# Will this change to a Trainium2 kernel pass its check?

The kernel runs 3 model parts in a row (gpt2xl, stablelm, starcoder3) on the 8 cores of one Trainium2 chip. It is written with Tile and Bass and kept as a source tree under src/, which a build step joins into one file. The check builds it, runs it in the instruction-level simulator with the race detector on, and compares the outputs with a reference. The source before the change passes.

## The change

~~~diff
--- a/src/common/consts.py
+++ b/src/common/consts.py
@@ -14,8 +14,7 @@
     g.memset(m.minus_half, -0.5)
     g.memset(m.V[:, :, :, 64:65], 1.0)
     for t in m.KTr:
-        m.nc.scalar.copy(t[64:65, :, :].rearrange("p s t -> p (s t)").rearrange("p (n e) -> p n e", e=128),
-                         m.ones[64:65, :].unsqueeze(1).to_broadcast([1, 12, 128]))
+        m.nc.vector.memset(t[64:65, :, :], 1.0)
 def rows(queue, stage, vector, at, n):
     full = n // 128
     queue.dma_start(stage[at:at + full, :], vector[0:full * 128].rearrange("(r c) -> r c", c=128))
--- a/src/common/exchange.py
+++ b/src/common/exchange.py
@@ -1,3 +1,5 @@
+from concourse import mybir
+from concourse.replica_groups import get_cc_xor_peer_info
 CHIP = [list(range(8))]
 def opened(m, outs, sems=1):
     return m.tc.collective(replica_groups=CHIP, sems=sems, shared_outs=outs)
@@ -7,4 +9,16 @@
 def scatter(m, cc, slot, out, src, pattern, **sizes):
     inc = cc.remote_dma_broadcast_einops(out, src, remote_sem=cc.sems[slot], rearrange=pattern, sizes=sizes)
     cc.wait_inc(cc.sems[slot], inc, acquire=[out])
+def to_rank0(m, cc, slot, out, dst, src):
+    peers = [get_cc_xor_peer_info(rank, rank) for rank in range(8)]
+    total = sum(p.peer_dma_mask.bit_count() for p in peers[1:])
+    for arm in m.tc.SwitchCoreId([mybir.EngineType.Pool]):
+        rank = arm.logical % 8
+        if rank:
+            peer = get_cc_xor_peer_info(arm.logical, rank, node_id_4=arm.node_id_4)
+            cc.remote_dma(dst(rank), src, remote_sem=cc.sems[slot], pid=peer.peer_pid, routing_id=peer.peer_routing_id,
+                          dma_engine_mask=peer.peer_dma_mask)
+        else:
+            cc.wait_entry_barrier(synchronizes=[out])
+            cc.wait_inc(cc.sems[slot], total, acquire=[out])
 
--- a/src/common/flip.py
+++ b/src/common/flip.py
@@ -18,11 +18,12 @@
                 o[1] = o[1] or mark
     s.last(m.pe, src, m.ident)
     return out
-def scaled(m, s, flipped, dst, gains, biases, *free):
-    first, marks = flipped[0][2], {}
+def scaled(m, s, flipped, dst, gains, biases, *free, first=None):
+    first, marks = first or m.dve, {}
+    other = m.act if first is m.dve else m.dve
     for k, (ps, mark, bank) in enumerate(flipped):
         r, out = ps.shape[0], dst(k)
-        line = m.dve if bank is first else m.act
+        line = first if bank is flipped[0][2] else other
         line.wait(mark, *free)
         if line is m.dve:
             inst = m.nc.vector.tensor_scalar(out, ps, gains(k, r), biases(k, r), ALU.mult, ALU.add)
--- a/src/common/stream.py
+++ b/src/common/stream.py
@@ -5,14 +5,14 @@
         self.m, self.n = m, 0
         self.slots = [Line(m, f"load{i}", None, step=16) for i in range(RING)]
         m.lines += self.slots
-    def load(self, s, dst, parts, *after, reads=()):
-        slot = self.slots[self.n % RING]
+    def load(self, s, dst, parts, *after, reads=(), by=None):
+        slot, line = self.slots[self.n % RING], by or self.m.sp
         self.n += 1
         if slot.n:
-            self.m.sp.wait((slot, slot.n, slot.part))
-        self.m.sp.wait(*after)
+            line.wait(slot.mark())
+        line.wait(*after)
         for to, src in parts:
-            mark = slot.tick(self.m.nc.sync.dma_start(to, src))
+            mark = slot.tick(line.e.dma_start(to, src))
         s.last(slot, dst, *reads)
         return mark
 def tiled(dst, src):
--- a/src/common/tables.py
+++ b/src/common/tables.py
@@ -11,6 +11,7 @@
     m.minus_half = p("minus_half", "K", 1792, [128, 1], F32)
     m.stage2 = p("stage2", "K", 4032, [80, 128])
     m.silu_free = [(), ()]
-    for name, shape in (("y0all", [768, 1600]), ("y1all", [256, 2048]), ("y2all", [24, 3072])):
-        setattr(m, name, m.nc.dram_tensor(name, shape, BF16)[:, :])
+    m.y0all = [m.nc.dram_tensor(f"y0all{h}", [8, 48, 1600], BF16)[:, :, :] for h in range(2)]
+    m.y1all = m.nc.dram_tensor("y1all", [8, 32, 2048], BF16)[:, :, :]
+    m.y2all = m.nc.dram_tensor("y2all", [24, 3072], BF16)[:, :]
 
--- a/src/gpt2xl/exchanges.py
+++ b/src/gpt2xl/exchanges.py
@@ -13,8 +13,13 @@
 def scatter_part(m, b):
     with exchange.opened(m, [m.recv[b]]) as cc:
         exchange.scatter(m, cc, 0, m.recv[b], m.part[b], "R (S a) n -> S (R a) n")
-def gather_y0(m, half):
+def send_y0(m, half):
     lo, hi = c.HALVES[half]
-    with exchange.opened(m, [m.y0all]) as cc:
-        exchange.gather(m, cc, 0, m.y0all[384 * half:384 * half + 384, :], m.y0[lo:hi, :], "R (i a) n -> S (i R a) n", i=3)
+    with exchange.opened(m, [m.y0all[half]]) as cc:
+        exchange.to_rank0(m, cc, 0, m.y0all[half], lambda rank: m.y0all[half][rank, :, :], m.y0[lo:hi, :])
+    m.nc.sync.dma_start(m.y0all[half][0, :, :], m.y0[lo:hi, :])
+def store_y0(m, half):
+    for i in range(3):
+        at = 384 * half + 128 * i
+        m.nc.sync.dma_start(m.outs[0][at:at + 128, :].rearrange("(r a) n -> r a n", r=8), m.y0all[half][:, 16 * i:16 * i + 16, :])
 
--- a/src/gpt2xl/front.py
+++ b/src/gpt2xl/front.py
@@ -2,26 +2,27 @@
 from src.common.lines import section
 from src.gpt2xl import config as c
 from src.gpt2xl import loads, norm1, qkv, vectors
-ORDER = "C0 C1 T0 C2 V0 T1 C3 V1 T2 C4 V2 Q00 T3 C5 Q01 T4 K00 V3 K01 T5 V4 Q10 V5 Q11 K10 K11".split()
+ORDER = "C0 C1 T0 C2 V0 T1 V1 C3 T2 V2 Q00 C4 T3 Q01 C5 T4 K00 V3 K01 T5 V4 Q10 V5 Q11 K10 K11".split()
 def run(m):
     with section(m, "front") as s:
         x = [loads.x(m, s, b) for b in range(3)]
         m.pid = m.nc.sync.partition_id()
         w = {"V": loads.heads(m, s, m.wv, "w_v")}
+        x.append(loads.x(m, s, 3))
+        w["Q"] = loads.heads(m, s, m.wq, "w_q")
+        x.append(loads.x(m, s, 4))
         stage, bv = vectors.of_heads(m, s)
-        w["Q"] = loads.heads(m, s, m.wq, "w_q")
-        centred, turned, x_free, xhat_free, used, cols = {}, {}, {}, {}, 0, None
+        centred, turned, xhat_free, used, cols = {}, {}, {}, 0, None
         for step in ORDER:
             b = int(step[1])
             if step[0] == "C":
-                if b > 2:
-                    x.append(loads.x(m, s, b, *x_free[b - 3]))
-                centred[b], x_free[b] = norm1.centre(m, s, b, x[b], (xhat_free.get(b - 2),))
+                centred[b] = norm1.centre(m, s, b, x[b], xhat_free.get(b - 3))
                 if b == 0:
                     w["K"] = loads.heads(m, s, m.wk, "w_k")
+                    x.append(loads.x(m, s, 5))
                 if b == 5:
                     vectors.rest(m, s)
-                    loads.big(m, s)
+                    loads.big(m, s, centred[5])
                 continue
             if step[0] == "T":
                 turned[b], xhat_free[b] = norm1.turn(m, s, b, centred[b])
--- a/src/gpt2xl/loads.py
+++ b/src/gpt2xl/loads.py
@@ -1,14 +1,15 @@
 from concourse import bass
 from src.common.stream import tiled
 from src.gpt2xl import config as c
-def x(m, s, b, *after):
-    return m.stream.load(s, m.xt[b % 3], [(m.xt[b % 3], m.ins["gpt2xl_x"][128 * b:128 * b + 128, :])], *after)
+def x(m, s, b):
+    return m.stream.load(s, m.xt[b], [(m.xt[b], m.ins["gpt2xl_x"][128 * b:128 * b + 128, :])])
 def heads(m, s, dst, name):
     w = m.ins["gpt2xl_" + name]
     return m.stream.load(s, dst, tiled(dst[:, :, 0:192], w[:, bass.ds(m.pid * 192, 192)]) + tiled(dst[:, :, 192:256], w[:, 1536:1600]))
-def big(m, s):
-    for dst, name in ((m.wo, "w_o"), (m.wup, "w_up"), (m.wdn, "w_down")):
+def big(m, s, *x_read):
+    for dst, name in ((m.wup, "w_up"), (m.wdn, "w_down")):
         m.stream.load(s, dst, tiled(dst, m.ins["gpt2xl_" + name]))
+    m.stream.load(s, m.wo, tiled(m.wo, m.ins["gpt2xl_w_o"]), *x_read)
 def owned(m, s):
     parts = []
     for b in range(c.BLOCKS):
--- a/src/gpt2xl/norm1.py
+++ b/src/gpt2xl/norm1.py
@@ -1,20 +1,17 @@
 from src.common import flip, norm
 from src.gpt2xl import config as c
 def centre(m, s, b, loaded, xhat_free):
-    x, mv, st = m.xt[b % 3], m.mv[b % 2], m.st[b % 2]
-    mark = norm.stats(m, s, x, c.CHUNKS, st, mv, (loaded, *xhat_free))
-    s.last(m.dve, x)
-    mark2 = norm.scales(m, s, mv, c.EPS, mark)
-    mark3 = norm.centred(m, s, m.act, m.xhat[b % 2], x, mv, loaded, mark2, *xhat_free)
-    return mark3, (mark, mark3)
+    x, mv, st = m.xt[b], m.mv[b % 2], m.st[b % 2]
+    mark = norm.scales(m, s, mv, c.EPS, norm.stats(m, s, x, c.CHUNKS, st, mv, (loaded,)))
+    return norm.centred(m, s, m.dve, m.xhat[b % 3], x, mv, mark, xhat_free)
 def columns(m, gain, bias):
     return [lambda k, r, at=at: m.cols1[0:r, at + k:at + k + 1] for at in (gain, bias)]
 def turn(m, s, b, mark):
     banks = [m.bank[2 * (b % 2)], m.bank[2 * (b % 2) + 1]]
     tiles = [(128 * k, c.krows(k)) for k in range(c.KT)]
-    ps = flip.transposes(m, s, m.xhat[b % 2], tiles, banks, 8, mark)
+    ps = flip.transposes(m, s, m.xhat[b % 3], tiles, banks, 8, mark)
     gains, biases = columns(m, 0, 13)
     at = 128 * (b % 3)
     dst = lambda k: m.hT[b // 3][0:c.krows(k), k, at:at + 128]
-    return flip.scaled(m, s, ps, dst, gains, biases), ps[-1][1]
+    return flip.scaled(m, s, ps, dst, gains, biases, first=m.act), ps[-1][1]
 
--- a/src/gpt2xl/plan.py
+++ b/src/gpt2xl/plan.py
@@ -6,8 +6,8 @@
     m.h2T = [p(f"h2T{h}", "D", h * 9984, [128, 8, c.KT, 48]) for h in range(2)]
     m.recv = [p(f"recv{b}", "D", b * 3200, [128, c.D]) for b in range(c.BLOCKS)]
     m.wq, m.wk, m.wv = (p(f"w{n}", "E", 6656 * i, [128, c.KT, 256]) for i, n in enumerate("qkv"))
-    m.xt = [p(f"xt{i}", "F", 3072 + 3200 * i, [128, c.D]) for i in range(3)]
-    m.xhat = [p(f"xhat{i}", "F", 12672 + 3200 * i, [128, c.D]) for i in range(2)]
+    m.xt = [p(f"xt{b}", "A", 3200 * b, [128, c.D]) for b in range(c.BLOCKS)]
+    m.xhat = [p(f"centred{i}", "F", 3072 + 3200 * i, [128, c.D]) for i in range(3)]
     m.PT = [p(f"PT{i}", "F", 7680 + 4608 * i, [128, 6, c.HALF]) for i in range(2)]
     m.mix = [p(f"mix{h}", "F", 16896 + 1536 * h, [128, 3, 256]) for h in range(2)]
     m.mixown = p("mixown", "F", 0, [112, 8, 192])
--- a/src/gpt2xl/vectors.py
+++ b/src/gpt2xl/vectors.py
@@ -6,15 +6,15 @@
     m.nc.vector.memset(m.stage1c, 0.0)
     for n, name in enumerate(("g_a", "b_a")):
         rows(m.nc.scalar, m.stage1, m.ins["gpt2xl_" + name], 13 * n, c.D)
-def heads(m, name, v):
+def heads(m, name, v, pid):
     at = 2 * name
-    own = lambda lo, n: v[bass.ds(m.pid * 192 + lo, n)][None, :]
+    own = lambda lo, n: v[bass.ds(pid * 192 + lo, n)][None, :]
     return [(m.stage1b[at:at + 1, :], own(0, 128)), (m.stage1b[at + 1:at + 2, 0:64], own(128, 64)), (m.stage1b[at + 1:at + 2, 64:128], v[1536:1600][None, :])]
 def of_heads(m, s):
-    i = m.ins
-    stage = m.stream.load(s, m.stage1b, heads(m, 0, i["gpt2xl_b_q"]) + heads(m, 1, i["gpt2xl_b_k"]))
+    i, pid = m.ins, m.nc.scalar.partition_id()
+    stage = m.stream.load(s, m.stage1b, heads(m, 0, i["gpt2xl_b_q"], pid) + heads(m, 1, i["gpt2xl_b_k"], pid), by=m.act)
     v = i["gpt2xl_b_v"]
-    bv = m.stream.load(s, m.bv, [(m.bv[:, 0:192], v[bass.ds(m.pid * 192, 192)][None, :]), (m.bv[:, 192:256], v[1536:1600][None, :])])
+    bv = m.stream.load(s, m.bv, [(m.bv[:, 0:192], v[bass.ds(pid * 192, 192)][None, :]), (m.bv[:, 192:256], v[1536:1600][None, :])], by=m.act)
     return stage, bv
 def rest(m, s):
     i, parts = m.ins, []
--- a/src/schedule.py
+++ b/src/schedule.py
@@ -77,7 +77,7 @@
         enter2.turn(m, s, centred[0], m.bank[4])
     enter2.gather(m)
     enter3.gather_residual(m)
-    exchanges.gather_y0(m, 0)
+    exchanges.send_y0(m, 0)
     block(m, 5, m.bank[5:8] + m.bank[0:1])
 def stablelm(m):
     with section(m, "hidden_a") as s:
@@ -90,12 +90,14 @@
                 m.stream.load(s, m.bo3, [(m.bo3, m.ins["starcoder3_b_o"][None, :])])
     with section(m, "finish_b") as s:
         finish.run(m, s, 1, m.bank[5:8], c1.CHUNKS)
-    exchanges.gather_y0(m, 1)
+    exchanges.send_y0(m, 1)
+    exchanges.store_y0(m, 0)
     with section(m, "hidden_b") as s:
         for f in range(4, c2.FT):
             hidden2.run(m, s, f, m.bank[1 + 2 * (f % 2):3 + 2 * (f % 2)])
         down2.pad(m, s)
     with section(m, "down2_0") as s:
+        weights(m, s, [(m.wo3, "starcoder3_w_o")])
         down2.run(m, s, 0, m.bank[4:8])
     enter3.gather_parts(m)
     with section(m, "down2_1") as s:
@@ -104,23 +106,24 @@
 def starcoder3(m):
     with section(m, "enter3") as s:
         mark = enter3.rows(m, s, m.bank[4:8])
-        weights(m, s, [(m.wo3, "starcoder3_w_o")], mark)
         ready = enter3.centre(m, s, mark)
         h3 = enter3.turn(m, s, ready, m.bank[0])
         project3.run(m, s, h3, m.bank[1])
     project3.scatter(m)
-    m.nc.sync.dma_start(m.outs[0], m.y0all, max_dma_last_dim=1600)
     with section(m, "finish2") as s:
         down2.finish(m, s, m.bank[2:6])
-    down2.output(m)
+    down2.send(m)
     with section(m, "attend3") as s:
         ready = rotary3.run(m, s, m.bank[0])
         past, new = m.bank[1:3], m.bank[3]
         views, marks = scores3.raw(m, s, ready, past, new)
         mark = scores3.minus_max(m, s, views, marks, new, past, m.bank[0])
         marks = scores3.exponentials(m, s, views, mark, new, past)
+        m.sp.wait(marks[0])
         values3.run(m, s, marks, m.bank[4], m.bank[5])
     values3.gather(m)
+    exchanges.store_y0(m, 1)
+    down2.store(m)
     with section(m, "output3") as s:
         output3.run(m, s, m.bank[6])
     output3.send(m)
--- a/src/stablelm/down.py
+++ b/src/stablelm/down.py
@@ -27,8 +27,12 @@
             mark = m.dve.tick(m.nc.vector.tensor_tensor(m.y1[:, a + cut:a + size], ps[:, cut:size], m.y0[0:32, 0:size - cut], ALU.add))
         bank.freed = (mark,)
         s.last(m.dve, bank.f32, m.y1, m.y0)
-def output(m):
+def send(m):
     with exchange.opened(m, [m.y1all]) as cc:
-        exchange.gather(m, cc, 0, m.y1all, m.y1, "R (j a) n -> S (j R a) n", j=2)
-    m.nc.sync.dma_start(m.outs[1], m.y1all[0:192, :])
+        exchange.to_rank0(m, cc, 0, m.y1all, lambda rank: m.y1all[rank, :, :], m.y1)
+    m.nc.sync.dma_start(m.y1all[0, :, :], m.y1)
+def store(m):
+    for j, owners in ((0, 8), (1, 4)):
+        m.nc.sync.dma_start(m.outs[1][128 * j:128 * j + 16 * owners, :].rearrange("(r a) n -> r a n", a=16),
+                            m.y1all[0:owners, 16 * j:16 * j + 16, :])
 
~~~

## Review

The diff puts six xt tiles into area A at 3200*b and stretches xhat to three tiles in area F. Which other tiles are placed in areas A and F, at what offsets, and in which files are those placements written?

~~~text
$ grep -rnE '"[AF]", |def p\(|y0all|y1all' src
src/starcoder3/plan.py:5:    m.KT3 = p("KT3", "A", 24576, [128, c.PAIRS, c.NJ, 128])
src/starcoder3/plan.py:40:    m.b3 = p("b3", "F", 17792, [1, 448])
src/schedule.py:112:    m.nc.sync.dma_start(m.outs[0], m.y0all, max_dma_last_dim=1600)
src/common/tables.py:14:    for name, shape in (("y0all", [768, 1600]), ("y1all", [256, 2048]), ("y2all", [24, 3072])):
src/gpt2xl/exchanges.py:18:    with exchange.opened(m, [m.y0all]) as cc:
src/gpt2xl/exchanges.py:19:        exchange.gather(m, cc, 0, m.y0all[384 * half:384 * half + 384, :], m.y0[lo:hi, :], "R (i a) n -> S (i R a) n", i=3)
src/gpt2xl/plan.py:9:    m.xt = [p(f"xt{i}", "F", 3072 + 3200 * i, [128, c.D]) for i in range(3)]
src/gpt2xl/plan.py:10:    m.xhat = [p(f"xhat{i}", "F", 12672 + 3200 * i, [128, c.D]) for i in range(2)]
src/gpt2xl/plan.py:11:    m.PT = [p(f"PT{i}", "F", 7680 + 4608 * i, [128, 6, c.HALF]) for i in range(2)]
src/gpt2xl/plan.py:12:    m.mix = [p(f"mix{h}", "F", 16896 + 1536 * h, [128, 3, 256]) for h in range(2)]
src/gpt2xl/plan.py:13:    m.mixown = p("mixown", "F", 0, [112, 8, 192])
src/gpt2xl/plan.py:14:    m.mix24 = p("mix24", "F", 3072, [112, 8, 64])
src/gpt2xl/plan.py:15:    m.mixT = p("mixT", "F", 4096, [128, c.KT, 112])
src/gpt2xl/plan.py:16:    m.xhat2 = p("xhat2", "F", 7680, [112, c.D])
src/gpt2xl/plan.py:17:    m.h2own = [p(f"h2own{h}", "F", 10880 + 1248 * h, [128, c.KT, 48]) for h in range(2)]
src/gpt2xl/plan.py:18:    m.part = [p(f"part{b}", "F", 3200 * b, [128, c.D]) for b in range(c.BLOCKS)]
src/gpt2xl/plan.py:25:    m.wo = p("wo", "A", 0, [128, c.KT, c.D])
src/stablelm/down.py:31:    with exchange.opened(m, [m.y1all]) as cc:
src/stablelm/down.py:32:        exchange.gather(m, cc, 0, m.y1all, m.y1, "R (j a) n -> S (j R a) n", j=2)
src/stablelm/down.py:33:    m.nc.sync.dma_start(m.outs[1], m.y1all[0:192, :])
src/stablelm/plan.py:7:    m.wd2 = p("wd2", "A", 0, [128, c.FT, c.D])
src/stablelm/plan.py:8:    m.xhatl = p("xhatl", "F", 4096, [32, c.D])
src/stablelm/plan.py:9:    m.h1own = [p(f"h1own{j}", "F", 8192 + 512 * j, [128, c.KT, 16]) for j in range(2)]
src/stablelm/plan.py:11:    m.gained = p("gained", "F", 0, [128, 2, 256], F32)
src/stablelm/plan.py:15:    m.recv2 = [p(f"recv2{j}", "F", 9600 + 4096 * j, [128, c.D]) for j in range(2)]
~~~

The grep showed wo and wd2 at A 0, KT3 at A 24576, and PT and part in F over the bytes of xhat. The hunks of src/schedule.py move store_y0, the store of y1 and the w_o load of starcoder3. In what order do sections, sends, stores and other sync-engine work stand in src/schedule.py?

~~~text
$ cat -n src/schedule.py | sed -n '1,80p'
1	from src.common import consts
2	from src.common.lines import section
3	from src.common.stream import tiled
4	from src.gpt2xl import attention, down, exchanges, finish, front, loads, norm2, project, up, vectors
5	from src.gpt2xl import config as c1
6	from src.stablelm import config as c2
7	from src.stablelm import down as down2
8	from src.stablelm import enter as enter2
9	from src.stablelm import hidden as hidden2
10	from src.starcoder3 import constants as constants3
11	from src.starcoder3 import enter as enter3
12	from src.starcoder3 import keys as keys3
13	from src.starcoder3 import output as output3
14	from src.starcoder3 import project as project3
15	from src.starcoder3 import rotary as rotary3
16	from src.starcoder3 import scores as scores3
17	from src.starcoder3 import values as values3
18	def weights(m, s, names, *after):
19	    for dst, name in names:
20	        m.stream.load(s, dst, tiled(dst, m.ins[name]), *after)
21	def prologue(m):
22	    vectors.first(m)
23	    consts.make(m)
24	    scratch = m.mixT.rearrange("p k t -> p (k t)")
25	    consts.pick(m, scratch[:, 0:128].rearrange("p (r a) -> p r a", r=8))
26	    constants3.pick8(m, scratch[0:64, 128:192].rearrange("p (r a) -> p r a", r=8))
27	    constants3.make(m)
28	    consts.columns(m, m.stage1, m.cols1, 26, 0)
29	def gpt2xl_attention(m):
30	    front.run(m)
31	    with section(m, "own") as s:
32	        rows = loads.owned(m, s)
33	        keys3.load(m, s, m.Kn, "k_past")
34	        weights(m, s, [(m.wg, "stablelm_w_gate"), (m.wu, "stablelm_w_up")])
35	        for t in (m.mixown, m.mix24):
36	            m.pool.tick(m.nc.gpsimd.memset(t[32:64, :, :], 0.0))
37	        s.last(m.pool, m.mixown, m.mix24)
38	        m.pool.settle()
39	        constants3.signed_sine(m, s)
40	        staged = consts.turned(m, s, m.stage1c, m.cols1, 30, 33, m.bank[6])
41	        consts.turned(m, s, m.stage2, m.cols2, 0, 80, m.bank[7])
42	        project.residual(m, s, staged, rows)
43	    state = ({}, {}, {})
44	    attention.run_a(m, state)
45	    exchanges.scatter_mix(m, 0)
46	    attention.run_b(m, state)
47	    exchanges.scatter_mix(m, 1)
48	def gpt2xl_middle(m):
49	    with section(m, "project") as s:
50	        rowd = loads.bias_down(m, s)
51	        mark = project.multiply(m, s, project.turned(m, s, m.bank[0:2]), m.bank[2:6])
52	        ready = norm2.run(m, s, mark, m.bank[6:8] + m.bank[0:2])
53	        norm2.with_bias(m, s, (rowd,), ready)
54	    exchanges.gather_h2(m)
55	    with section(m, "keys") as s:
56	        keys3.turn(m, s, m.bank[2:6])
57	    with section(m, "up0") as s:
58	        up.run(m, s, 0, m.bank[0:4], lambda mark: (weights(m, s, [(m.wd2, "stablelm_w_down")], mark), keys3.load(m, s, m.V3, "v_past")))
59	    with section(m, "up1") as s:
60	        up.run(m, s, 1, m.bank[0:4])
61	def block(m, b, banks, before=None):
62	    with section(m, f"down{b}") as s:
63	        if before:
64	            before(s)
65	        down.run(m, s, b, banks)
66	    exchanges.scatter_part(m, b)
67	def gpt2xl_down(m):
68	    low, high = m.bank[0:4], m.bank[4:8]
69	    for b in range(4):
70	        block(m, b, (high, low)[b % 2])
71	    centred = {}
72	    def sums(s):
73	        mark = finish.run(m, s, 0, high, c2.STATS, enter2.statistics(m, s))
74	        centred[0] = enter2.centre(m, s, mark)
75	    block(m, 4, low, sums)
76	    with section(m, "turn2") as s:
77	        enter2.turn(m, s, centred[0], m.bank[4])
78	    enter2.gather(m)
79	    enter3.gather_residual(m)
80	    exchanges.gather_y0(m, 0)
~~~

The placement grep left open who else runs between the moved stores. The hunks at line 90 and line 104 of src/schedule.py reorder the w_o load and output stores. Which calls stand between down2, values3.gather and output3.send in the old source?

~~~text
$ cat -n src/schedule.py | sed -n '80,140p'
80	    exchanges.gather_y0(m, 0)
81	    block(m, 5, m.bank[5:8] + m.bank[0:1])
82	def stablelm(m):
83	    with section(m, "hidden_a") as s:
84	        for f in range(4):
85	            hidden2.run(m, s, f, m.bank[1 + 2 * (f % 2):3 + 2 * (f % 2)])
86	            if not f:
87	                after = m.pe.mark()
88	                weights(m, s, [(m.w3[:, :, 0:384], "starcoder3_w_q"), (m.w3[:, :, 384:416], "starcoder3_w_k"), (m.w3[:, :, 416:448], "starcoder3_w_v")], after)
89	                m.stream.load(s, m.b3, [(m.b3[:, a:a + n], m.ins["starcoder3_" + name][None, :]) for a, name, n in ((0, "b_q", 384), (384, "b_k", 32), (416, "b_v", 32))])
90	                m.stream.load(s, m.bo3, [(m.bo3, m.ins["starcoder3_b_o"][None, :])])
91	    with section(m, "finish_b") as s:
92	        finish.run(m, s, 1, m.bank[5:8], c1.CHUNKS)
93	    exchanges.gather_y0(m, 1)
94	    with section(m, "hidden_b") as s:
95	        for f in range(4, c2.FT):
96	            hidden2.run(m, s, f, m.bank[1 + 2 * (f % 2):3 + 2 * (f % 2)])
97	        down2.pad(m, s)
98	    with section(m, "down2_0") as s:
99	        down2.run(m, s, 0, m.bank[4:8])
100	    enter3.gather_parts(m)
101	    with section(m, "down2_1") as s:
102	        down2.run(m, s, 1, m.bank[0:4])
103	    down2.scatter(m)
104	def starcoder3(m):
105	    with section(m, "enter3") as s:
106	        mark = enter3.rows(m, s, m.bank[4:8])
107	        weights(m, s, [(m.wo3, "starcoder3_w_o")], mark)
108	        ready = enter3.centre(m, s, mark)
109	        h3 = enter3.turn(m, s, ready, m.bank[0])
110	        project3.run(m, s, h3, m.bank[1])
111	    project3.scatter(m)
112	    m.nc.sync.dma_start(m.outs[0], m.y0all, max_dma_last_dim=1600)
113	    with section(m, "finish2") as s:
114	        down2.finish(m, s, m.bank[2:6])
115	    down2.output(m)
116	    with section(m, "attend3") as s:
117	        ready = rotary3.run(m, s, m.bank[0])
118	        past, new = m.bank[1:3], m.bank[3]
119	        views, marks = scores3.raw(m, s, ready, past, new)
120	        mark = scores3.minus_max(m, s, views, marks, new, past, m.bank[0])
121	        marks = scores3.exponentials(m, s, views, mark, new, past)
122	        values3.run(m, s, marks, m.bank[4], m.bank[5])
123	    values3.gather(m)
124	    with section(m, "output3") as s:
125	        output3.run(m, s, m.bank[6])
126	    output3.send(m)
127	def run(m):
128	    prologue(m)
129	    gpt2xl_attention(m)
130	    gpt2xl_middle(m)
131	    gpt2xl_down(m)
132	    stablelm(m)
133	    starcoder3(m)
~~~

The w_o load of starcoder3 waited on mark from enter3.rows at src/schedule.py:107; the diff moves it into section down2_0 with no wait. Where does wo3 lie, and which tiles share its area?

~~~text
$ grep -rnE 'p\(f?"[A-Za-z0-9_{}]+", "|wo3|wdn|wup' src
src/starcoder3/output.py:12:    pairs = [(m.mixc[:, h, :], m.wo3[:, h, :]) for h in range(24)] + [(m.ones[0:1, 0:24], m.bo3)]
src/starcoder3/plan.py:5:    m.KT3 = p("KT3", "A", 24576, [128, c.PAIRS, c.NJ, 128])
src/starcoder3/plan.py:6:    m.Kn = p("Kn", "E", 0, [128, c.PAIRS, c.NJ, 128])
src/starcoder3/plan.py:7:    m.V3 = p("V3", "E", 0, [128, c.PAIRS, c.NJ, 128])
src/starcoder3/plan.py:8:    m.y0odd = p("y0odd", "B", 16896, [64, 1600])
src/starcoder3/plan.py:9:    m.w3 = p("w3", "B", 20800, [128, c.KT, 448])
src/starcoder3/plan.py:10:    m.wo3 = p("wo3", "C", 0, [128, c.KT, 384])
src/starcoder3/plan.py:11:    m.p16 = p("p16", "D", 0, [128, 2048])
src/starcoder3/plan.py:12:    m.p8 = p("p8", "D", 4096, [64, 2048])
src/starcoder3/plan.py:13:    m.x3 = p("x3", "D", 8192, [24, c.D])
src/starcoder3/plan.py:14:    m.xhat3 = p("xhat3", "D", 14336, [24, 2048])
src/starcoder3/plan.py:15:    m.y3 = p("y3", "D", 0, [24, 384])
src/starcoder3/plan.py:16:    m.x3own = p("x3own", "D", 1024, [24, 384])
src/starcoder3/plan.py:17:    m.mixc = p("mixc", "D", 18432, [128, 24, 24])
src/starcoder3/plan.py:18:    m.h3T = p("h3T", "G", 8192, [128, c.KT, 24])
src/starcoder3/plan.py:19:    m.q3 = p("q3", "B", 0, [24, 448], F32)
src/starcoder3/plan.py:20:    m.q72 = p("q72", "B", 1792, [72, 128], F32)
src/starcoder3/plan.py:21:    m.kn = p("kn", "B", 2304, [3, 256], F32)
src/starcoder3/plan.py:22:    m.vn = p("vn", "B", 3328, [3, 256], F32)
src/starcoder3/plan.py:23:    m.vnb = p("vnb", "B", 4352, [3, 256])
src/starcoder3/plan.py:24:    m.turn = [p(f"turn{i}", "B", 4864 + 512 * i, [72, 128], F32) for i in range(2)]
src/starcoder3/plan.py:25:    m.turn += [p(f"turn{i}", "D", i * 1024, [3, 256], F32) for i in (2, 3)]
src/starcoder3/plan.py:26:    m.qr = p("qr", "B", 5888, [72, 128])
src/starcoder3/plan.py:27:    m.kr = p("kr", "B", 6144, [3, 256])
src/starcoder3/plan.py:28:    m.qT3 = p("qT3", "B", 6656, [128, 72])
src/starcoder3/plan.py:29:    m.kT3 = p("kT3", "B", 6816, [128, 2, 3])
src/starcoder3/plan.py:30:    m.mx3 = [p(f"mx3{i}", "B", 6848 + 160 * i, [128, 72]) for i in range(3)]
src/starcoder3/plan.py:31:    m.snb = p("snb", "B", 7328, [3, 72])
src/starcoder3/plan.py:32:    m.diag = p("diag", "B", 7488, [72, 72])
src/starcoder3/plan.py:33:    m.neg72 = p("neg72", "B", 7648, [72, 1], F32)
src/starcoder3/plan.py:34:    m.bo3 = p("bo3", "B", 7680, [1, 384])
src/starcoder3/plan.py:35:    m.P3 = p("P3", "G", 0, [128, c.NJ, c.NS])
src/starcoder3/plan.py:36:    m.pnew = p("pnew", "G", 1600, [3, 72])
src/starcoder3/plan.py:37:    m.mixT3 = p("mixT3", "G", 1792, [128, 72])
src/starcoder3/plan.py:38:    m.rs = p("rs", "G", 1984, [128, 72], F32)
src/starcoder3/plan.py:39:    m.mixall = p("mixall", "G", 2304, [128, 8, 72])
src/starcoder3/plan.py:40:    m.b3 = p("b3", "F", 17792, [1, 448])
src/starcoder3/plan.py:41:    m.gained3 = p("gained3", "D", 4096, [128, c.KT, 24], F32)
src/starcoder3/plan.py:42:    m.mv3 = p("mv3", "K", 2272, [24, 4], F32)
src/starcoder3/plan.py:43:    m.cosb = p("cosb", "K", 3040, [72, 64])
(107 lines in all)
~~~

The listing put wo3 at C 0 and stopped at 40 lines, so its neighbours were not shown. wo3 is 24 pairs of 384 if KT is 24. Which tiles of src/stablelm/plan.py lie in area C over the bytes of wo3, and which lie in the other areas?

~~~text
$ cat -n src/stablelm/plan.py | sed -n '1,40p'
1	from src.common.arena import F32
2	from src.stablelm import config as c
3	def place(m):
4	    p = m.arena.place
5	    m.wg = p("wg", "C", 0, [128, c.KT, c.FF])
6	    m.wu = p("wu", "C", 22528, [128, c.KT, c.FF])
7	    m.wd2 = p("wd2", "A", 0, [128, c.FT, c.D])
8	    m.xhatl = p("xhatl", "F", 4096, [32, c.D])
9	    m.h1own = [p(f"h1own{j}", "F", 8192 + 512 * j, [128, c.KT, 16]) for j in range(2)]
10	    m.h1T = p("h1T", "B", 0, [128, 16, 256])
11	    m.gained = p("gained", "F", 0, [128, 2, 256], F32)
12	    m.part2 = [p(f"part2{j}", "B", 8448 + 4096 * j, [128, c.D]) for j in range(2)]
13	    m.hid2 = p("hid2", "G", 0, [128, c.FT, c.T])
14	    m.silu = [p(f"silu{i}", "G", 2304 + 768 * i, [128, c.T], F32) for i in range(2)]
15	    m.recv2 = [p(f"recv2{j}", "F", 9600 + 4096 * j, [128, c.D]) for j in range(2)]
16	    m.y1 = p("y1own", "G", 4096, [32, c.D])
17	    m.st2 = p("st2", "K", 1824, [32, 5, 6], F32)
18	    m.mv2 = p("mv2", "K", 2272, [32, 4], F32)
~~~

wg starts at C 0 like wo3, so the w_o load in section down2_0 writes bytes that the gate matmuls read. What do section, last, settle and wait in src/common/lines.py do, and does entering or leaving a section order the sync and act queues behind the PE reads?

~~~text
$ grep -rnE '^' src/common/lines.py
1:from contextlib import contextmanager
2:class Line:
3:    def __init__(self, m, name, engine, step=1):
4:        self.name, self.e, self.sem, self.step = name, engine, m.tc.alloc_semaphore("line_" + name), step
5:        self.n, self.seen, self.part = 0, {}, None
6:    def tick(self, inst):
7:        inst.then_inc(self.sem, self.step)
8:        self.n += self.step
9:        return self, self.n, self.part
10:    def wait(self, *marks):
11:        for mark in marks:
12:            if mark is None or mark[2] != self.part or self.seen.get(mark[0].name, 0) >= mark[1]:
13:                continue
14:            self.seen[mark[0].name] = mark[1]
15:            self.e.wait_ge(mark[0].sem, mark[1])
16:    def mark(self):
17:        return self, self.n, self.part
18:    def settle(self):
19:        self.wait(self.mark())
20:class Section:
21:    def __init__(self, m, serial):
22:        self.m, self.ends, self.serial = m, {}, serial
23:    def last(self, line, *tensors):
24:        for t in tensors:
25:            name = t.tensor.name
26:            self.ends.setdefault(name, [self.m.arena.whole[name], {}])[1][line.name] = (line, line.n)
27:    def fill(self, done):
28:        for t, by in self.ends.values():
29:            for line, n in by.values():
30:                done.setdefault((line.sem, n), []).append(t)
31:        for line in self.m.lines:
32:            if line.n:
33:                done.setdefault((line.sem, line.n), [])
34:@contextmanager
35:def section(m, name):
36:    done, s = {}, Section(m, m.sections)
37:    m.sections += 1
38:    for line in m.lines:
39:        line.n, line.seen, line.part = 0, {}, s.serial
40:    with m.tc.tile_critical(name=name, done=done):
(48 lines in all)
~~~

A section resets its lines and hands Tile a done map, so order across sections comes from Tile. Open hazards: wo3 over wg, xt under wo, slot counts with act as issuer, xhat reuse, marks[0] on sp, and the rank-0 send. Where does the library define collective, wait_entry_barrier, remote_dma and their barriers?

~~~text
$ grep -rnE 'wait_entry_barrier|def collective|def remote_dma|def wait_inc|shared_outs|get_cc_xor_peer_info|class .*Collective|entry barrier' lib/concourse
(library or docs, not printed)
~~~

The grep pointed to lib/concourse/kernels/custom_comms/integration.py, line 404 for barrier signals and line 7088 for collective; the bodies are still unread. The diff's to_rank0 resembles a send to one rank, and output3.send ends the function starcoder3 at src/schedule.py:126. How does src/starcoder3/output.py send, count and wait, and what does it wait for before wo3?

~~~text
$ cat -n src/starcoder3/output.py | sed -n '1,60p'
1	from concourse import mybir
2	from src.common import exchange, gemm
3	from src.starcoder3 import config as c
4	ALU = mybir.AluOpType
5	def run(m, s, bank):
6	    v, marks = m.nc.vector, []
7	    for g in range(2):
8	        src = m.mixall.rearrange("p c (g t x) -> p g x c t", g=2, t=3)[:, g]
9	        marks.append(m.dve.tick(v.tensor_copy(m.mixc[:, 12 * g:12 * g + 12, :].rearrange("p x (c t) -> p x c t", c=8), src)))
10	    s.last(m.dve, m.mixall, m.mixc)
11	    ps = bank.f32[0:24, 0:384]
12	    pairs = [(m.mixc[:, h, :], m.wo3[:, h, :]) for h in range(24)] + [(m.ones[0:1, 0:24], m.bo3)]
13	    m.dve.wait(gemm.chain(m, s, ps, bank, pairs, *marks))
14	    mark = m.dve.tick(v.tensor_tensor(m.y3, ps, m.x3own, ALU.add))
15	    bank.freed = (mark,)
16	    s.last(m.dve, m.y3, m.x3own, bank.f32)
17	def send(m):
18	    with exchange.opened(m, [m.y2all]) as cc:
19	        exchange.gather(m, cc, 0, m.y2all, m.y3, "R t n -> S t (R n)")
20	    m.nc.sync.dma_start(m.outs[2], m.y2all)
~~~

Output3.send uses the all-rank gather that the diff replaces elsewhere, so to_rank0 has no printed model; wo3 is read at src/starcoder3/output.py:12. Non-zero ranks send without a wait_inc in their arm and, after send_y0(0), go on to down5 and scatter_part 5. What do the docs say on entry barriers, semaphores of successive collectives and sends that one rank alone receives?

~~~text
$ grep -rnE 'entry.barrier|remote_sem|wait_inc|shared_outs|SwitchCoreId|get_cc_xor|peer_dma_mask' docs
(library or docs, not printed)
~~~

The docs grep pointed to docs/trainium-docs/programming-models/02-tile.md: line 120 says that the engines of a critical section without done= by default wait at its start for the wait_incs on collectives' sems that Tile has already scheduled in the context, and line 329 wants a wait_inc traced once the core's own sends of the counted set are, and ahead of any next collective that shares both replica groups and stream, or the semaphore. In the diff only rank 0's arm has a wait_inc. What do lines 290 to 345 there say of barriers, arms and counts?

~~~text
$ cat -n docs/trainium-docs/programming-models/02-tile.md | sed -n '280,345p'
(library or docs, not printed)
~~~

Docs line 329 asks for a wait_inc, behind the core's own sends of the counted set, ahead of the next collective with equal groups and stream or with that semaphore; in to_rank0 the wait sits in rank 0's arm, ahead of scatter_part 5 and gather_parts, and docs line 319 points to TileCollectiveContext in concourse/tile.py. Which lines there concern the entry barrier and TileCollectiveContext?

~~~text
$ grep -rnE 'entry barrier|wait_entry_barrier|class TileCollectiveContext|def remote_dma|def wait_inc|def collective' lib/concourse/tile.py
(library or docs, not printed)
~~~

The grep pointed to lib/concourse/tile.py: lines 724 and 2561 concern the wait for the entry barrier, and line 603 opens TileCollectiveContext. Its text was not shown. Which rules there bind a semaphore on rank 0, the senders' missing wait_inc, and the next collective on the same group?

~~~text
$ cat -n lib/concourse/tile.py | sed -n '603,682p'
(library or docs, not printed)
~~~

TileCollectiveContext answered in part: successive collectives alike in groups, stream and barrier setting share barrier semaphores, save those that an entry keeps, and there a core's own receives, unless settled, hold back its next ready signal. How the barrier counts its signals was not shown. Other hazards stay open: marks[0] on sp, the norm and flip rewrites, slot counts with act. Does the check report a semaphore race?

## Verdict

1. The change replaces the gathers of y0 and y1 with to_rank0. Ranks 1 to 7 send; rank 0 alone waits for arrivals.
2. Before, each rank sent and received. Per lib/concourse/tile.py:618-623, successive collectives alike in groups, stream and barrier setting share barrier semaphores, save those that an entry keeps, and there a core cannot signal collective k+1 before its own receives of k, unless settled, have landed. Those receives showed that the senders had passed barrier k.
3. Now a non-zero rank receives nothing in k. After send_y0(0) it runs down5 and signals the barrier of scatter_part 5 (src/schedule.py:61-66, 80-81); after send_y0(1) the next collective is gather_parts (line 100). A slower rank can still wait at barrier k, so a signal of k+1 likely meets that wait. This risk weighs most. It stays open whether each barrier semaphore has one signaller.
4. wo3 lies at C 0, over wg (src/stablelm/plan.py:5). It is loaded in down2_0, after hidden_b; section order likely guards it, but the arena was not read.
5. xt lies under wo at A 0; the wo load waits for centred[5], which DVE makes after its earlier reads. KT3 starts at A 24576, above the six xt tiles, which end at 6*3200 = 19200.
6. xhat reuse waits for the turn of b-3, which ORDER puts first.
7. Open: sp.wait(marks[0]) with no later sp tick in the lines read, another possible semaphore race; norm, flip and act slot counts.

Forecast: semaphore race.

## The check

~~~text
tile_stack_gpt2xl_stablelm_starcoder3.py: 41 modules, 1346 lines
E   concourse.bass_interp.WorkerRaceCondition: Worker process crashed during simulation: 1 (exit code 1), 2 (exit code 1), 3 (exit code 1), 4 (exit code 1), 5 (exit code 1), 6 (exit code 1), 7 (exit code 1), 8 (exit code 1)
E   Worker 1 raised bass_rust.SemaphoreRace: Pool (I-2421) waits for semaphore $255 monotonic_255 >= 176, which can be met by core 4 (I-2414) (incremented it to 162), core 2 (I-2414) (incremented it to 164), core 1 (I-2414) (incremented it to 166), core 6 (I-2414) (incremented it to 168), core 7 (I-2414) (incremented it to 170), core 0 (I-2414) (incremented it to 172), core 3 (I-2414) (incremented it to 174), core 5 (I-2414) (incremented it to 176) and also by core 7 (I-2414) (incremented it to 170), core 0 (I-2414) (incremented it to 172), core 3 (I-2414) (incremented it to 174), core 5 (I-2414) (incremented it to 176), core 4 (I-3040) (incremented it to 178), core 1 (I-3040) (incremented it to 180), core 2 (I-3040) (incremented it to 182), core 6 (I-3040) (incremented it to 184): on hardware the wait may pass after either.
E   (The other workers' errors are in this exception's `raised`, and on stderr.)
1 failed
~~~

## Finding the cause

The check reports a SemaphoreRace: a Pool wait for monotonic_255 >= 176 can be met by increments of I-2414 and, already, of I-3040 from cores 1, 2, 4 and 6. Earlier grep pointed to lib/concourse/tile.py:2266 for collective. Which arguments there, such as alternate_barrier_sems, stream or entry, separate the barrier of a collective from the next one's?

~~~text
$ cat -n lib/concourse/tile.py | sed -n '2266,2345p'
(library or docs, not printed)
~~~

Lines 2266-2345 show alternate_barrier_sems as a keyword that takes two sets of barrier semaphores per group and stream; the rules for mixing it stand further on and were cut. What do lines 2345 to 2424 of lib/concourse/tile.py say of its safe use when some cores only send?

~~~text
$ cat -n lib/concourse/tile.py | sed -n '2345,2424p'
(library or docs, not printed)
~~~

Lines 2363-2367 of lib/concourse/tile.py say that alternate_barrier_sems belongs where transfers do not tie all cores of the group to each other, and that it gives two barrier sets in turn. Which source lines does check.log give for I-2414, I-2421 and I-3040?

~~~text
$ grep -rnE 'I-2414|I-2421|I-3040|schedule.py|exchange.*\.py' check.log
31:bass_rust.SemaphoreRace: core 4 (I-3040) increments semaphore 255:monotonic_255 from 178 to 180 and is ordered neither after Pool (I-2424)'s wait for it >= 176 nor after core 2 (I-2414) (incremented it to 162), core 4 (I-2414) (incremented it to 164), core 1 (I-2414) (incremented it to 166), core 6 (I-2414) (increme
47:bass_rust.SemaphoreRace: core 4 (I-3040) increments semaphore 255:monotonic_255 from 178 to 180 and is ordered neither after Pool (I-2423)'s wait for it >= 176 nor after core 4 (I-2414) (incremented it to 162), core 2 (I-2414) (incremented it to 164), core 1 (I-2414) (incremented it to 166), core 6 (I-2414) (increme
61:bass_rust.SemaphoreRace: Pool (I-2421) waits for semaphore $255 monotonic_255 >= 176, which can be met by core 4 (I-2414) (incremented it to 162), core 2 (I-2414) (incremented it to 164), core 1 (I-2414) (incremented it to 166), core 6 (I-2414) (incremented it to 168), core 7 (I-2414) (incremented it to 170), core 0
77:bass_rust.SemaphoreRace: core 4 (I-3040) increments semaphore 255:monotonic_255 from 178 to 180 and is ordered neither after Pool (I-2417)'s wait for it >= 176 nor after core 4 (I-2414) (incremented it to 162), core 2 (I-2414) (incremented it to 164), core 6 (I-2414) (incremented it to 166), core 1 (I-2414) (increme
91:bass_rust.SemaphoreRace: Pool (I-2425) waits for semaphore $255 monotonic_255 >= 176, which can be met by core 4 (I-2414) (incremented it to 162), core 2 (I-2414) (incremented it to 164), core 1 (I-2414) (incremented it to 166), core 6 (I-2414) (incremented it to 168), core 7 (I-2414) (incremented it to 170), core 3
105:bass_rust.SemaphoreRace: Pool (I-2418) waits for semaphore $255 monotonic_255 >= 176, which can be met by core 4 (I-2414) (incremented it to 162), core 2 (I-2414) (incremented it to 164), core 1 (I-2414) (incremented it to 166), core 6 (I-2414) (incremented it to 168), core 7 (I-2414) (incremented it to 170), core 
119:bass_rust.SemaphoreRace: Pool (I-2420) waits for semaphore $255 monotonic_255 >= 176, which can be met by core 4 (I-2414) (incremented it to 162), core 2 (I-2414) (incremented it to 164), core 1 (I-2414) (incremented it to 166), core 6 (I-2414) (incremented it to 168), core 7 (I-2414) (incremented it to 170), core 
135:bass_rust.SemaphoreRace: core 1 (I-3040) increments semaphore 255:monotonic_255 from 178 to 180 and is ordered neither after Pool (I-2419)'s wait for it >= 176 nor after core 4 (I-2414) (incremented it to 162), core 2 (I-2414) (incremented it to 164), core 1 (I-2414) (incremented it to 166), core 6 (I-2414) (increm
150:E   Worker 1 raised bass_rust.SemaphoreRace: Pool (I-2421) waits for semaphore $255 monotonic_255 >= 176, which can be met by core 4 (I-2414) (incremented it to 162), core 2 (I-2414) (incremented it to 164), core 1 (I-2414) (incremented it to 166), core 6 (I-2414) (incremented it to 168), core 7 (I-2414) (increment
~~~

The cure may belong in exchange.opened of src/common/exchange.py if each collective opens there. Which lines of src/ call tc.collective, exchange.opened, gather, scatter or to_rank0, and so share the barrier semaphores that the message names?

~~~text
$ grep -rnE 'tc\.collective|opened\(|exchange\.|to_rank0\(' src
src/starcoder3/output.py:18:    with exchange.opened(m, [m.y2all]) as cc:
src/starcoder3/output.py:19:        exchange.gather(m, cc, 0, m.y2all, m.y3, "R t n -> S t (R n)")
src/starcoder3/values.py:26:    with exchange.opened(m, [m.mixall]) as cc:
src/starcoder3/values.py:27:        exchange.gather(m, cc, 0, m.mixall, m.mixT3, "R p n -> S p R n")
src/starcoder3/project.py:9:    with exchange.opened(m, [m.q72, m.kn, m.vn], sems=3) as cc:
src/starcoder3/project.py:10:        exchange.scatter(m, cc, 0, m.q72, m.q3[:, 0:384].rearrange("t (h e) -> t h e", h=3), "R (S t) h e -> S (R t h) e")
src/starcoder3/project.py:11:        exchange.scatter(m, cc, 1, m.kn, m.q3[:, 384:416], "R (S t) n -> S t (R n)")
src/starcoder3/project.py:12:        exchange.scatter(m, cc, 2, m.vn, m.q3[:, 416:448], "R (S t) n -> S t (R n)")
src/starcoder3/enter.py:6:    with exchange.opened(m, [m.p16, m.p8], sems=2) as cc:
src/starcoder3/enter.py:7:        exchange.gather(m, cc, 0, m.p16, m.part2[0][1:33:2, :], "R p n -> S (R p) n")
src/starcoder3/enter.py:8:        exchange.gather(m, cc, 1, m.p8, m.part2[0][33:49:2, :], "R p n -> S (R p) n")
src/starcoder3/enter.py:10:    with exchange.opened(m, [m.y0odd]) as cc:
src/starcoder3/enter.py:11:        exchange.gather(m, cc, 0, m.y0odd, m.y0[1:16:2, :], "R p n -> S (R p) n")
src/common/exchange.py:4:def opened(m, outs, sems=1):
src/common/exchange.py:5:    return m.tc.collective(replica_groups=CHIP, sems=sems, shared_outs=outs)
src/common/exchange.py:12:def to_rank0(m, cc, slot, out, dst, src):
src/gpt2xl/exchanges.py:5:    with exchange.opened(m, [m.mixown, m.mix24], sems=2) as cc:
src/gpt2xl/exchanges.py:6:        exchange.scatter(m, cc, 0, m.mixown[lo:hi, :, :], m.mix[half][:, :, 0:192], "R (S a) i f -> S (i a) R f")
src/gpt2xl/exchanges.py:7:        exchange.scatter(m, cc, 1, m.mix24[lo:hi, :, :], m.mix[half][:, :, 192:256], "R (S a) i f -> S (i a) R f")
src/gpt2xl/exchanges.py:9:    with exchange.opened(m, m.h2T, sems=2) as cc:
src/gpt2xl/exchanges.py:11:            exchange.gather(m, cc, h, m.h2T[h].rearrange("p r k t -> p r (k t)"), m.h2own[h].rearrange("p k t -> p (k t)"),
src/gpt2xl/exchanges.py:14:    with exchange.opened(m, [m.recv[b]]) as cc:
src/gpt2xl/exchanges.py:15:        exchange.scatter(m, cc, 0, m.recv[b], m.part[b], "R (S a) n -> S (R a) n")
src/gpt2xl/exchanges.py:18:    with exchange.opened(m, [m.y0all[half]]) as cc:
src/gpt2xl/exchanges.py:19:        exchange.to_rank0(m, cc, 0, m.y0all[half], lambda rank: m.y0all[half][rank, :, :], m.y0[lo:hi, :])
src/stablelm/down.py:16:    with exchange.opened(m, m.recv2, sems=2) as cc:
src/stablelm/down.py:18:            exchange.scatter(m, cc, j, m.recv2[j], m.part2[j], "R (S a) n -> S (R a) n")
src/stablelm/down.py:31:    with exchange.opened(m, [m.y1all]) as cc:
src/stablelm/down.py:32:        exchange.to_rank0(m, cc, 0, m.y1all, lambda rank: m.y1all[rank, :, :], m.y1)
src/stablelm/enter.py:37:    with exchange.opened(m, [m.h1T], sems=2) as cc:
src/stablelm/enter.py:39:            exchange.gather(m, cc, j, m.h1T[:, 8 * j:8 * j + 8, :], m.h1own[j].rearrange("p k a -> p (k a)"), "R p f -> S p R f")
~~~

The log repeats the race on monotonic_255 without giving source lines, and the grep shows one tc.collective, in exchange.opened, behind each listed exchange. In trace order the send of y0 half 0 is the eleventh collective and scatter_part 5 the twelfth. Does alternating two barrier sets in exchange.opened clear the race?

The message names Pool's wait for monotonic_255 >= 176, met by eight increments of I-2414 (162 to 176) and also by I-3040 from faster cores (178 to 184). A barrier adds 8*2 = 16, so 176 is the eleventh collective: two scatter_mix, gather_h2, scatter_part 0 to 4, enter2.gather, gather_residual, then send_y0(0). I-3040 is likely scatter_part 5, the twelfth. The gather made each core receive from all before its next ready signal. The call of to_rank0 in send_y0 leaves ranks 1 to 7 with no arrival, so a fast rank signals the next barrier while another still waits for the eleventh. The collective opened in src/common/exchange.py still uses one barrier set, although such a body needs alternate_barrier_sems.

~~~diff
--- a/src/common/exchange.py
+++ b/src/common/exchange.py
@@ -2,7 +2,7 @@
 from concourse.replica_groups import get_cc_xor_peer_info
 CHIP = [list(range(8))]
 def opened(m, outs, sems=1):
-    return m.tc.collective(replica_groups=CHIP, sems=sems, shared_outs=outs)
+    return m.tc.collective(replica_groups=CHIP, sems=sems, shared_outs=outs, alternate_barrier_sems=True)
 def gather(m, cc, slot, out, src, pattern, **sizes):
     inc = cc.remote_dma_broadcast_einops(out, src, remote_sem=cc.sems[slot], repeat=pattern, sizes=sizes)
     cc.wait_inc(cc.sems[slot], inc, acquire=[out])
~~~

The check likely passes. Successive barriers use different semaphores, and a core can signal a set again only after passing the barrier between, which needs a signal from each core that has left the earlier one. Whether another fault hides behind this race has not been seen.

~~~text
tile_stack_gpt2xl_stablelm_starcoder3.py: 41 modules, 1346 lines
E   concourse.bass_interp.WorkerFailure: Worker process crashed during simulation: 3 (exit code 1), 5 (exit code 1)
E   Worker 3 raised bass_rust.NonfiniteError: y0all0 has 179200 nan elements, 87.5%
E   caused by RuntimeError: in instruction I-3831: OpDebugInfo(OpDebugInfoData { op_name: None, tensorizer_id: None, filename: Some("tile_stack_gpt2xl_stablelm_starcoder3.py"), lineno: Some(391), bass_funcname: Some("gpt2xl_exchanges__store_y0"), kernel_name: Some("test_tile_stack_gpt2xl_stablelm_starcoder3:timed_kernel"), 
E   (The other workers' errors are in this exception's `raised`, and on stderr.)
1 failed
~~~

The barrier race no longer appears, so the answer is yes for that race; now store_y0 on core 2 (worker 3) reads y0all0 with 7 of 8 slots NaN, since ranks other than 0 receive nothing. What does check.log show of how outputs of the eight cores are taken and compared?

~~~text
$ grep -rnE 'timed_kernel|out_specs|shard_map|assert|compare|allclose|rank|test_tile|jnp|np\.|NonfiniteError|\.py:[0-9]+' check.log
17:RuntimeError: in instruction I-3831: OpDebugInfo(OpDebugInfoData { op_name: None, tensorizer_id: None, filename: Some("tile_stack_gpt2xl_stablelm_starcoder3.py"), lineno: Some(391), bass_funcname: Some("gpt2xl_exchanges__store_y0"), kernel_name: Some("test_tile_stack_gpt2xl_stablel
33:bass_rust.NonfiniteError: y0all0 has 179200 nan elements, 87.5%
35:RuntimeError: in instruction I-3831: OpDebugInfo(OpDebugInfoData { op_name: None, tensorizer_id: None, filename: Some("tile_stack_gpt2xl_stablelm_starcoder3.py"), lineno: Some(391), bass_funcname: Some("gpt2xl_exchanges__store_y0"), kernel_name: Some("test_tile_stack_gpt2xl_stablel
51:bass_rust.NonfiniteError: y0all0 has 179200 nan elements, 87.5%
66:E   Worker 3 raised bass_rust.NonfiniteError: y0all0 has 179200 nan elements, 87.5%
67:E   caused by RuntimeError: in instruction I-3831: OpDebugInfo(OpDebugInfoData { op_name: None, tensorizer_id: None, filename: Some("tile_stack_gpt2xl_stablelm_starcoder3.py"), lineno: Some(391), bass_funcname: Some("gpt2xl_exchanges__store_y0"), kernel_name: Some("test_tile_stack_
70:INFO     concourse:_compat.py:1108   [tile-sched] seeded slot tags at schedule_block entry: 0
71:INFO     concourse:_compat.py:1108 coresim phase load the stock activation tables: 0.27s wall, 0.27s cpu in this process
72:INFO     concourse:_compat.py:1108 coresim shared blob: 0.06GiB/core x 8 cores = 0.50GiB (poisoned at alloc) less 0.24GiB of inputs used in place; top mems: gpt2xl_w_v=0.00GiB, gpt2xl_w_q=0.00GiB, gpt2xl_w_o=0.00GiB, gpt2xl_w_k=0.00GiB, stablelm_w_up=0.00GiB, stablelm_w_gate=0.00GiB, stablelm_w_down=0.00GiB, gpt2xl_
73:INFO     concourse:_compat.py:1108 coresim phase allocate and poison shared mems (83 mems): 0.05s wall, 0.22s cpu in this process
74:INFO     concourse.worker_tree:worker_tree.py:479 forking 8 workers one after another
75:INFO     concourse:_compat.py:1108 coresim phase fork 8 workers: 0.12s wall, 0.09s cpu in this process
76:INFO     concourse:_compat.py:1108 coresim phase copy 0.1 GB of inputs into 8 cores (0.3 GB used in place): 0.01s wall, 0.05s cpu in this process
~~~

The log gives the failing test and lines but no text of the comparison, so the rule for outputs of cores 1 to 7 was not shown. The store on those ranks needs a core-dependent guard. Where is SwitchCoreId defined and used in lib/concourse, and for which engines?

~~~text
$ grep -rnE 'SwitchCoreId\(|def SwitchCoreId' lib/concourse
(library or docs, not printed)
~~~

The grep pointed to lib/concourse/tile.py:2623 for SwitchCoreId, and to uses in lib/concourse/kernels/custom_comms that pass Pool. Does its text allow the SP engine, a dma_start in one arm, and arms that issue nothing?

~~~text
$ cat -n lib/concourse/tile.py | sed -n '2610,2689p'
(library or docs, not printed)
~~~

Lines 2623-2660 of lib/concourse/tile.py allow an engine list, yield arms that may issue different work, and raise each semaphore lane at the join to the highest value that any arm reached, so an SP arm on rank 0 alone looks possible. How are m.outs declared in src/, and does any line say which cores' outputs count?

~~~text
$ grep -rnE 'outs\b.*=|m\.outs|ExternalOutput|rank 0|core 0|replicat|out_spec|y0all|y1all' src
src/main.py:20:    m = SimpleNamespace(tc=tc, nc=nc, outs=[o[:, :] for o in outs], arena=Arena(nc), pid=None)
src/starcoder3/output.py:20:    m.nc.sync.dma_start(m.outs[2], m.y2all)
src/common/tables.py:14:    m.y0all = [m.nc.dram_tensor(f"y0all{h}", [8, 48, 1600], BF16)[:, :, :] for h in range(2)]
src/common/tables.py:15:    m.y1all = m.nc.dram_tensor("y1all", [8, 32, 2048], BF16)[:, :, :]
src/common/exchange.py:4:def opened(m, outs, sems=1):
src/common/exchange.py:5:    return m.tc.collective(replica_groups=CHIP, sems=sems, shared_outs=outs, alternate_barrier_sems=True)
src/gpt2xl/exchanges.py:18:    with exchange.opened(m, [m.y0all[half]]) as cc:
src/gpt2xl/exchanges.py:19:        exchange.to_rank0(m, cc, 0, m.y0all[half], lambda rank: m.y0all[half][rank, :, :], m.y0[lo:hi, :])
src/gpt2xl/exchanges.py:20:    m.nc.sync.dma_start(m.y0all[half][0, :, :], m.y0[lo:hi, :])
src/gpt2xl/exchanges.py:24:        m.nc.sync.dma_start(m.outs[0][at:at + 128, :].rearrange("(r a) n -> r a n", r=8), m.y0all[half][:, 16 * i:16 * i + 16, :])
src/stablelm/down.py:31:    with exchange.opened(m, [m.y1all]) as cc:
src/stablelm/down.py:32:        exchange.to_rank0(m, cc, 0, m.y1all, lambda rank: m.y1all[rank, :, :], m.y1)
src/stablelm/down.py:33:    m.nc.sync.dma_start(m.y1all[0, :, :], m.y1)
src/stablelm/down.py:36:        m.nc.sync.dma_start(m.outs[1][128 * j:128 * j + 16 * owners, :].rearrange("(r a) n -> r a n", a=16),
src/stablelm/down.py:37:                            m.y1all[0:owners, 16 * j:16 * j + 16, :])
~~~

The grep showed outs set at src/main.py:20, no line on which cores' outputs count, and stores of both y0all and y1all that read all rank slots. Does src/main.py say how outs enter the kernel and how its program is wrapped for eight cores?

~~~text
$ cat -n src/main.py | sed -n '1,45p'
1	from types import SimpleNamespace
2	from src import schedule
3	from src.common import lines, tables
4	from src.common.arena import Arena
5	from src.common.stream import Stream
6	from src.gpt2xl import plan as plan1
7	from src.stablelm import plan as plan2
8	from src.starcoder3 import plan as plan3
9	ALL = ("core_a", "core_b", "hbm")
10	def input_shard_spec():
11	    return {
12	        "gpt2xl_w_up": (None, ALL), "gpt2xl_b_up": (ALL,), "gpt2xl_w_down": (ALL, None),
13	        "stablelm_w_gate": (None, ALL), "stablelm_w_up": (None, ALL), "stablelm_w_down": (ALL, None),
14	        "starcoder3_w_q": (None, ALL), "starcoder3_b_q": (ALL,), "starcoder3_w_k": (None, ALL), "starcoder3_b_k": (ALL,),
15	        "starcoder3_w_v": (None, ALL), "starcoder3_b_v": (ALL,), "starcoder3_w_o": (None, ALL), "starcoder3_b_o": (ALL,),
16	        "starcoder3_k_past": (ALL, None, None, None), "starcoder3_v_past": (ALL, None, None, None),
17	    }
18	def tile_stack_gpt2xl_stablelm_starcoder3_kernel(tc, ins, outs):
19	    nc = tc.nc
20	    m = SimpleNamespace(tc=tc, nc=nc, outs=[o[:, :] for o in outs], arena=Arena(nc), pid=None)
21	    m.ins = {k: v[tuple(slice(None) for _ in v.shape)] for k, v in ins.items()}
22	    m.bank = m.arena.bank
23	    tables.place(m)
24	    plan1.place(m)
25	    plan2.place(m)
26	    plan3.place(m)
27	    with tc.manual_schedule():
28	        lines.make(m)
29	        m.stream = Stream(m)
30	        schedule.run(m)
~~~

Lines 1-30 of src/main.py show a manual schedule and no statement on which cores' outputs count, so that question stays open. The guard needs the engine behind nc.sync. Is EngineType.SP the name that library code passes, and do any kernels there switch on it?

~~~text
$ grep -rnE 'EngineType\.SP\b' lib/concourse/kernels
(nothing)
~~~

The grep for EngineType.SP in lib/concourse/kernels found nothing, so the name stays likely rather than shown; lib/concourse/tile.py:2643-2648 permits arms with different work. Slots 1 to 7 are written on rank 0 alone, yet each rank stores them. Does a store limited to rank 0 clear the NaN read?

The message names a DMA of store_y0 that reads y0all0 with 179200 NaN elements, 87.5 percent, which is 7 of 8 rank slots. In to_rank0 the remote_dma of ranks 1 to 7 targets rank 0, and the local dma_start at src/gpt2xl/exchanges.py:20 fills slot 0 on each core. Slots 1 to 7 therefore stay poisoned on the other ranks, but store_y0 at line 24 reads all eight slots on each core. The store at src/stablelm/down.py:36-37 reads y1all the same way. The change from gather to to_rank0 left the stores unguarded. Whether outputs of the other ranks are compared was not shown; the name to_rank0 suggests that rank 0 alone has to hold them.

~~~diff
--- a/src/common/exchange.py
+++ b/src/common/exchange.py
@@ -9,6 +9,10 @@
 def scatter(m, cc, slot, out, src, pattern, **sizes):
     inc = cc.remote_dma_broadcast_einops(out, src, remote_sem=cc.sems[slot], rearrange=pattern, sizes=sizes)
     cc.wait_inc(cc.sems[slot], inc, acquire=[out])
+def on_rank0(m):
+    for arm in m.tc.SwitchCoreId([mybir.EngineType.SP]):
+        if arm.logical % 8 == 0:
+            yield arm
 def to_rank0(m, cc, slot, out, dst, src):
     peers = [get_cc_xor_peer_info(rank, rank) for rank in range(8)]
     total = sum(p.peer_dma_mask.bit_count() for p in peers[1:])
--- a/src/gpt2xl/exchanges.py
+++ b/src/gpt2xl/exchanges.py
@@ -19,7 +19,8 @@
         exchange.to_rank0(m, cc, 0, m.y0all[half], lambda rank: m.y0all[half][rank, :, :], m.y0[lo:hi, :])
     m.nc.sync.dma_start(m.y0all[half][0, :, :], m.y0[lo:hi, :])
 def store_y0(m, half):
-    for i in range(3):
-        at = 384 * half + 128 * i
-        m.nc.sync.dma_start(m.outs[0][at:at + 128, :].rearrange("(r a) n -> r a n", r=8), m.y0all[half][:, 16 * i:16 * i + 16, :])
+    for _ in exchange.on_rank0(m):
+        for i in range(3):
+            at = 384 * half + 128 * i
+            m.nc.sync.dma_start(m.outs[0][at:at + 128, :].rearrange("(r a) n -> r a n", r=8), m.y0all[half][:, 16 * i:16 * i + 16, :])
 
--- a/src/stablelm/down.py
+++ b/src/stablelm/down.py
@@ -32,7 +32,8 @@
         exchange.to_rank0(m, cc, 0, m.y1all, lambda rank: m.y1all[rank, :, :], m.y1)
     m.nc.sync.dma_start(m.y1all[0, :, :], m.y1)
 def store(m):
-    for j, owners in ((0, 8), (1, 4)):
-        m.nc.sync.dma_start(m.outs[1][128 * j:128 * j + 16 * owners, :].rearrange("(r a) n -> r a n", a=16),
-                            m.y1all[0:owners, 16 * j:16 * j + 16, :])
+    for _ in exchange.on_rank0(m):
+        for j, owners in ((0, 8), (1, 4)):
+            m.nc.sync.dma_start(m.outs[1][128 * j:128 * j + 16 * owners, :].rearrange("(r a) n -> r a n", a=16),
+                                m.y1all[0:owners, 16 * j:16 * j + 16, :])
 
~~~

The NaN read likely disappears, because ranks 1 to 7 no longer read the slots that nobody writes there. The check likely passes if it compares outputs of rank 0; if it compares each rank, it likely reports poisoned outputs on the others. The engine name SP may also be refused.

~~~text
tile_stack_gpt2xl_stablelm_starcoder3.py: 41 modules, 1352 lines
Relative error of output 0 in the simulator: 3.959e-03
Relative error of output 1 in the simulator: 5.571e-03
Relative error of output 2 in the simulator: 6.178e-03
1 passed
~~~

The fix was run again with one part left out at a time (lines of the changed kernel):
- src/common/exchange.py:5: needed; without it: E   concourse.bass_interp.WorkerRaceCondition: Worker process crashed during simulation: 1 (exit code 1), 2 (exit code 1), 3 (exit code 1), 4 (exit code 1), 5 (exit code 1), 6 (exit code 1), 7 (exit c
- src/common/exchange.py:12: needed; without it: 
- src/gpt2xl/exchanges.py:22: needed; without it: E   concourse.bass_interp.WorkerFailure: Worker process crashed during simulation: 2 (exit code 1), 3 (exit code 1), 4 (exit code 1), 6 (exit code 1)
- src/stablelm/down.py:35: needed; without it: E   concourse.bass_interp.WorkerFailure: Worker process crashed during simulation: 3 (exit code 1), 7 (exit code 1), 8 (exit code 1)

## Why

In to_rank0 (src/common/exchange.py) ranks 1 to 7 send and rank 0 alone announces arrivals, so no arrival ties a sender to the other cores. The check reported that Pool's wait for monotonic_255 >= 176 could be met by I-2414 and also by I-3040, by trace order likely the barriers of send_y0(0) and scatter_part 5. Leaving alternate_barrier_sems=True out of the final fix brought back a WorkerRaceCondition.

The first try, forecast as a likely pass, left store_y0 reading all slots of y0all0 on every rank, though on ranks 1 to 7 only slot 0 is written: worker 3 met 87.5% NaN.

In these runs, collectives without alternate_barrier_sems held with gathers of y0 and y1 and raced with sends to rank 0; with it, and those stores on rank 0 alone, the sends held.

Read before the verdict: src/schedule.py:1-80, src/schedule.py:80-140, src/stablelm/plan.py:1-40, src/starcoder3/output.py:1-60, docs/trainium-docs/programming-models/02-tile.md:280-345, lib/concourse/tile.py:603-682.
